# Will this change to a Trainium2 kernel pass its check?

The kernel runs 3 model parts in a row (nemotron, olmoe, olmo) on the 8 cores of one Trainium2 chip. It is written with Tile and Bass and kept as a source tree under src/, which a build step joins into one file. The check builds it, runs it in the instruction-level simulator with the race detector on, and compares the outputs with a reference. The source before the change passes.

## The change

~~~diff
--- a/src/main.py
+++ b/src/main.py
@@ -76,9 +76,8 @@
     with L.block("all"):
         olmo.alloc_sent(L)
         olmo.attend(L)
-        first_moves = nemotron_finish.output_moves(first, second.x_nat)
-        store_on_rank0(L, [*first_moves, *olmoe_down.output_moves(second, B, L.xn[:])])
         olmo.project_and_add(L)
         olmo.feed_forward(L)
-        olmo.finish(L, (second.x_nat, second.theirs, second.y_rest, first.y_a, first.y_b))
+        moves = nemotron_finish.output_moves(first, second.x_nat) + olmoe_down.output_moves(second, B, L.xn[:])
+        olmo.finish(L, lambda: store_on_rank0(L, moves), (second.x_nat, second.theirs, second.y_rest, first.y_a, first.y_b))
 
--- a/src/olmo/stages.py
+++ b/src/olmo/stages.py
@@ -3,7 +3,7 @@
 from src.common.hw import BF16, CORES, F32, LN_EXP, SILU
 from src.common.layer import Layer
 from src.common.matmul import keep_warm
-from src.common.order import settle
+from src.common.order import landed, settle
 from src.olmo import loads
 from src.olmo.attention import (
     denominators, keys_transpose, normalise, open_scores, open_values, scores, send_mix, softmax, weighted_values,
@@ -110,8 +110,10 @@
     down(L, range(3, FH))
     clear_gap(L)
     finish_down(L)
-def finish(L, stored):
+def finish(L, store, stored):
     L.xchg.scatter([(L.z_all[:], L.z_mine[:])], "R (k p) (S f) -> S (R p) k f", {"p": ZP})
+    landed(L.nc.sync, [L.z_mine])
+    store()
     first_residual_rows(L)
     settle(L.nc.gpsimd, (L.ss_mine, L.a_mine, L.b_mine, L.z_mine))
     keep_warm(L, WARM_Z)
--- a/src/olmoe/overflow.py
+++ b/src/olmoe/overflow.py
@@ -13,7 +13,7 @@
     L.over = L.consts.tile([T, DT], BF16, "over")
     nc.gpsimd.memset(L.over[:], 0.0)
     most = nc.values_load(L.top_count[0:1, 0:1], min_val=0, max_val=T)
-    with tc.If(most > 4):
+    with tc.If(most > CAP):
         overflow_body(L)
     nc.scalar.preload_act_table_set(LN_EXP)
 def overflow_body(L):
~~~

## Review

The change moves the rank 0 stores into finish, behind the scatter of z_mine and a landed on it, and changes the overflow threshold from 4 to CAP. The question for this call is what src/olmoe/overflow.py guards with the condition and which assumptions the body makes about the count.

~~~text
$ cat -n src/olmoe/overflow.py | sed -n '1,80p'
1	import concourse.bass as bass
2	from src.common.arena import Slots
3	from src.common.evacuate import times_columns, times_rows
4	from src.common.hw import ACT, ALU, BF16, CORES, F32, LN_EXP
5	from src.common.matmul import accumulate, transpose_into
6	from src.common.norm import inverse_root, sum_squares
7	from src.common.stream import by_partition
8	from src.olmoe.config import CAP, D, DT, F, KT, T, TEAM, XC, XT
9	from src.olmoe.plan import OVER_STAGE
10	from src.olmoe.qkv import rows_of
11	def overflow(L):
12	    nc, tc = L.nc, L.tc
13	    L.over = L.consts.tile([T, DT], BF16, "over")
14	    nc.gpsimd.memset(L.over[:], 0.0)
15	    most = nc.values_load(L.top_count[0:1, 0:1], min_val=0, max_val=T)
16	    with tc.If(most > 4):
17	        overflow_body(L)
18	    nc.scalar.preload_act_table_set(LN_EXP)
19	def overflow_body(L):
20	    a = L.over_a
21	    hT = transposed_rows(L)
22	    junk = L.arena.tile([T, D], BF16, "over_junk", OVER_STAGE[0])
23	    rstd = a.tile([T, 1], F32, "over_rstd")
24	    sum_squares(L, junk[:], L.x2[:], rstd[:])
25	    inverse_root(L, rstd[:], rstd[:], 1.0 / D)
26	    gate = a.tile([T, XC], F32, "over_gate")
27	    L.nc.vector.scalar_tensor_tensor(
28	        out=gate[:], in0=L.slot[:, XT:], scalar=float(CAP), in1=L.gates[:, XT:],
29	        op0=ALU.is_ge, op1=ALU.mult,
30	    )
31	    times_rows(L, gate[:], gate[:], rstd[:])
32	    stage = Slots(L.arena, OVER_STAGE)
33	    team = a.tile([128, TEAM, 4, T], BF16, "over_team")
34	    hidT = a.tile([128, 4, T], BF16, "over_hidT")
35	    every = L.over_b.tile([128, CORES, F], BF16, "over_every")
36	    act, hid = L.over_c.tile([T, F], F32, "over_act"), L.over_c.tile([T, F], BF16, "over_hid")
37	    ps_o = L.ps([T, DT], ring="y")
38	    for e in range(XC):
39	        hidden_rows(L, e, hT, stage, rstd, gate, act, hid)
40	        transpose_into(L, hidT[:], [hid[:, i::4] for i in range(4)])
41	        with L.xchg.block("overflow", [every], sems=1):
42	            L.xchg.gather([(every[:], hidT[:].rearrange("p k t -> p (k t)"))])
43	        down_rows(L, e, every, team, stage, ps_o)
44	    L.nc.vector.tensor_copy(out=L.over[:], in_=ps_o[:])
45	def transposed_rows(L):
46	    hT = L.over_a.tile([128, KT, T], BF16, "over_hT")
47	    for n in range(4):
48	        ps = L.ps([128, 4, T])
49	        for i in range(4):
50	            accumulate(L, ps[:, i], [(L.x2[:, rows_of(*divmod(4 * n + i, 8))], L.ident[:])])
51	        times_columns(L, hT[:, 4 * n : 4 * n + 4], ps[:], L.gm[:, 4 * n : 4 * n + 4])
52	    return hT
53	def hidden_rows(L, e, hT, stage, rstd, gate, act, hid):
54	    pair = []
55	    for name in ("w_gate", "w_up"):
56	        ps = L.ps([T, F])
57	        for n in range(4):
58	            c, h = divmod(n, 2)
59	            w = stage.tile([128, 4, F], BF16, "over_w")
60	            src = L.ins[name][e].rearrange("(c p h j) f -> c h p j f", c=2, h=2, j=4)[c, h]
61	            L.stream.load_now(w[:], src)
62	            accumulate(L, ps[:], [(hT[:, 4 * n + j], w[:, j]) for j in range(4)], start=n == 0, stop=n == 3)
63	        pair.append(ps)
64	    L.nc.scalar.activation(out=act[:], in_=pair[0][:], func=ACT.Silu, scale=rstd[:])
65	    L.nc.vector.scalar_tensor_tensor(
66	        out=hid[:], in0=pair[1][:], scalar=gate[:, e : e + 1], in1=act[:],
67	        op0=ALU.mult, op1=ALU.mult,
68	    )
69	def down_rows(L, e, every, team, stage, ps_o):
70	    L.nc.scalar.copy(
71	        out=team[:].rearrange("p r k t -> p r (k t)"),
72	        in_=every[:, bass.ds(L.program.pid_act // TEAM * TEAM, TEAM)],
73	    )
74	    for r in range(TEAM):
75	        w = stage.tile([128, 4, DT], BF16, "over_w")
76	        L.stream.load_now(w[:], by_partition(L.ins["w_down"][XC * r + e], 4))
77	        accumulate(
78	            L, ps_o[:], [(team[:, r, i], w[:, i]) for i in range(4)],
79	            start=(e == 0 and r == 0), stop=(e == XC - 1 and r == TEAM - 1),
80	        )
~~~

The previous lines left open what CAP is. The question for this call is where CAP is defined, which value it has, and which lines of src/ use it as the bound on rows per expert.

~~~text
$ grep -rnE '\bCAP\b|top_count' src
src/olmoe/down.py:5:from src.olmoe.config import CAP, DT, T, TEAM, XC, XT
src/olmoe/down.py:28:    rows, dn = slice(0, CAP * (XC - 1)), dns[r % 2]
src/olmoe/down.py:36:    s = slice(CAP * (XC - 1), CAP * XC)
src/olmoe/down.py:51:            s = slice(CAP * x, CAP * (x + 1))
src/olmoe/down.py:53:                ps[s, :], lhsT=L.hid_all[:, r, 128 * i + CAP * x : 128 * i + CAP * (x + 1)],
src/olmoe/experts.py:5:from src.olmoe.config import BEHIND, CAP, D, DT, F, HALF, KH, T, TEAM, XC
src/olmoe/experts.py:13:        L.hT = L.placed_all([128, 4, XC * CAP], BF16, "hT", 4)
src/olmoe/experts.py:39:            s, split = slice(CAP * e, CAP * (e + 1)), n == 1 and e == XC - 1
src/olmoe/experts.py:53:    most, last = slice(0, CAP * (XC - 1)), slice(CAP * (XC - 1), CAP * XC)
src/olmoe/routing.py:4:from src.olmoe.config import CAP, T, TEAM, X, XC, XT
src/olmoe/routing.py:19:    take = L.early.tile([T, n, CAP], BF16, "take")
src/olmoe/routing.py:21:        out=take[:], in0=over_last(slot[:], CAP), in1=over_middle(L.iota[:], n), op=ALU.is_equal
src/olmoe/routing.py:24:    L.take = L.consts.tile([T, XC * CAP], BF16, "take_own")
src/olmoe/routing.py:26:    L.take_f = L.consts.tile([T, XC * CAP], F32, "take_f")
src/olmoe/routing.py:44:        p = slice(e * CAP, (e + 1) * CAP)
src/olmoe/routing.py:56:    L.top_count = L.consts.tile([1, 1], I32, "top_count")
src/olmoe/routing.py:57:    nc.vector.tensor_reduce(out=L.top_count[:], in_=count[:], axis=AX.X, op=ALU.max)
src/olmoe/config.py:15:CAP = 32
src/olmoe/overflow.py:8:from src.olmoe.config import CAP, D, DT, F, KT, T, TEAM, XC, XT
src/olmoe/overflow.py:15:    most = nc.values_load(L.top_count[0:1, 0:1], min_val=0, max_val=T)
src/olmoe/overflow.py:28:        out=gate[:], in0=L.slot[:, XT:], scalar=float(CAP), in1=L.gates[:, XT:],
src/olmoe/constants.py:7:from src.olmoe.config import CAP, D, EPS, KT, T, TEAM, TR, X, XC, XT
src/olmoe/constants.py:16:    L.iota = sb.tile([128, CAP], F32, "iota")
src/olmoe/constants.py:18:        L.iota[:], pattern=[[1, CAP]], base=0, channel_multiplier=0,
~~~

CAP is 32 in src/olmoe/config.py line 15. The change edits finish in src/olmo/stages.py, whose remaining lines were not in the diff. The question for this call is what that file imports and what attend does in order.

~~~text
$ cat -n src/olmo/stages.py | sed -n '1,80p'
1	from src.common.arena import Slots
2	from src.common.constants import cleared
3	from src.common.hw import BF16, CORES, F32, LN_EXP, SILU
4	from src.common.layer import Layer
5	from src.common.matmul import keep_warm
6	from src.common.order import settle
7	from src.olmo import loads
8	from src.olmo.attention import (
9	    denominators, keys_transpose, normalise, open_scores, open_values, scores, send_mix, softmax, weighted_values,
10	)
11	from src.olmo.config import (
12	    B, DC, EARLY, FH, GP, HL, NG, NL, NR, NT, PARTS, ROW, ROWS, ROWS2, WARM_A, WARM_B, WARM_K, WARM_X, WARM_Z,
13	    ZP,
14	)
15	from src.olmo.constants import build_attention_constants, build_gains, build_rotation, build_row_selector
16	from src.olmo.finish import (
17	    clear_gap, first_residual_rows, second_residual, send_to_rank0, settle_on_sp, sum_partials,
18	)
19	from src.olmo.mlp import down, finish_down, gate_up, open_mlp, silu_product, transpose_hidden
20	from src.olmo.oproj import first_residual, output_projection, residual_on_pe
21	from src.olmo.plan import KEY_RING, PLAN
22	from src.olmo.qkv import (
23	    norm_factors, place_v, project_qk, project_v, rotate_qk, send_square_sums, sum_x, transpose_x,
24	)
25	def open_layer(program):
26	    L = Layer(program, "olmo", 2, PLAN)
27	    L.v_dram = L.nc.dram_tensor("v_new_rows", [B, NL], BF16)
28	    L.key_ring = Slots(L.arena, KEY_RING)
29	    L.kt = {}
30	    return L
31	def prepare(L):
32	    L.stream.load_small("rows", loads.rows(L))
33	    L.nc.scalar.preload_act_table_set(LN_EXP)
34	    build_attention_constants(L)
35	def prepare_on_pe(L):
36	    build_rotation(L)
37	    build_gains(L)
38	    build_row_selector(L)
39	def alloc_sent(L):
40	    L.a_mine = L.small.tile([B, NL], BF16, "a_mine")
41	    L.b_mine = L.small.tile([B, ROW], F32, "b_mine")
42	    L.d_mine = L.placed([B, ROW], F32, "d_mine")
43	    L.ss_m = cleared(L.nc, L.placed([ROWS2, 1], F32, "ss_m"), 1.0)
44	    L.junk = L.placed_all([B, 128], BF16, "junk", 2)
45	def alloc_received(L):
46	    L.x_halves = L.placed([B, CORES, 4 * 128], BF16, "x_halves")
47	    L.ss_all = L.placed([CORES, ROWS + B], F32, "ss_all")
48	    return [L.x_halves, L.ss_all]
49	def transpose_keys(L, groups):
50	    for g in groups:
51	        L.kt[g] = keys_transpose(L, g)
52	def project(L):
53	    transpose_keys(L, range(EARLY - 1))
54	    open_scores(L)
55	    transpose_keys(L, [EARLY - 1])
56	    keep_warm(L, WARM_K)
57	    transpose_x(L)
58	    project_qk(L)
59	    sum_x(L)
60	    send_square_sums(L)
61	    rotate_qk(L)
62	    project_v(L)
63	def attend(L):
64	    place_v(L)
65	    for rnd in range(NR):
66	        for g in range(max(NT * rnd, EARLY), NT * (rnd + 1)):
67	            transpose_keys(L, [g])
68	            if g == NG - 2:
69	                norm_factors(L)
70	        if rnd == NR - 1:
71	            for s in range(NR):
72	                scores(L, s, 4)
73	        for bank in range(4):
74	            scores(L, rnd, bank)
75	    L.stream.load("w_o_gate_up", loads.w_o_gate_up(L))
76	    softmax(L)
77	    open_values(L)
78	    first = PARTS[0][1] * HL // GP
79	    for g in range(NG):
80	        weighted_values(L, g)
~~~

Hazards to follow: the moved stores read tiles whose memory later stages may reuse, the sync engine blocks on z_mine, and over depends on the overflow body. The tiles named by placed take their offsets from PLAN, imported in src/olmo/stages.py line 21 from src/olmo/plan.py. The question for this call is which offsets the third layer's tiles have, among them xn.

~~~text
$ cat -n src/olmo/plan.py | sed -n '1,80p'
1	from src.common.arena import bytes_of, PAGE, PAGES, Plan, STRIP_B, STRIP_C, STRIP_D
2	from src.common.exchange import Shared
3	from src.common.hw import BF16, CORES, F32, KIB
4	from src.olmo.config import B, NL, ROW, ROWS, ROWS2, ZP
5	QKV = [PAGES[p] for p in (16, 17, 18)]
6	KEYS = [PAGES[p] for p in (19, 20, 21, 12, 9, 10)]
7	VALUES = [PAGES[p] for p in (11, 0, 1, 2, 3, 4)]
8	CONSTS = PAGES[13] - STRIP_C - bytes_of([CORES, ROWS + B], F32)
9	PLACES = {
10	    "x_halves": PAGES[5], "xn": PAGES[5] + 8256,
11	    "ss_all": STRIP_C + CONSTS,
12	    "a_all": PAGES[5], "b_all": PAGES[5] + 4096, "z_all": PAGES[6],
13	    "xt": PAGES[5] + 12736,
14	    "d_all": STRIP_D, "d_mine": STRIP_D + 2080, "ss_m": STRIP_D + 2624, "junk0": STRIP_D + 2656,
15	    "junk1": STRIP_D + 2912,
16	    "wo": QKV[0],
17	    "g0": KEYS[0], "g1": KEYS[1], "g2": KEYS[2], "g3": KEYS[3],
18	    "u0": KEYS[4], "u1": KEYS[5], "u2": QKV[1], "u3": QKV[2],
19	    "d00": VALUES[0], "d02": VALUES[1], "d10": VALUES[2], "d12": VALUES[3],
20	    "d130": VALUES[3] + PAGE // 2, "d131": VALUES[3] + PAGE // 2 + PAGE // 4,
21	    "x1n": VALUES[4], "res": VALUES[5], "sg": VALUES[5] + PAGE // 2,
22	}
23	PLACES |= {name: at for name, at in zip(("wq", "wk", "wv"), QKV)}
24	PLACES |= {f"k{n}": KEYS[n // 2] + PAGE // 2 * (n % 2) for n in range(12)}
25	PLACES |= {f"v{n}": VALUES[n // 2] + PAGE // 2 * (n % 2) for n in range(12)}
26	AREAS = {
27	    "consts": (STRIP_C, CONSTS),
28	    "small": (STRIP_B, PAGES[12] - STRIP_B),
29	    "work": (PAGES[7] + 4 * KIB, 12 * KIB),
30	    "mlp": (PAGES[13] + 14 * KIB, 8 * KIB),
31	}
32	KEY_RING = [PAGES[13], PAGES[13] + 14 * KIB, PAGES[13] + 18 * KIB, PAGES[7] + 4 * KIB, PAGES[8], PAGES[8] + 4 * KIB]
33	KEY_RING += [PLACES[f"k{n}"] for n in range(6)]
34	BANKS = {"main": (5, 6, 7, 3, 4), "tp": (0, 1, 2)}
35	BLOCKS = {
36	    "all": (5, {
37	        "a_all": Shared([B, CORES, NL], BF16),
38	        "b_all": Shared([B, CORES, ROW], F32), "z_all": Shared([128, B // ZP, NL], BF16),
39	        "d_all": Shared([ROWS2, CORES // 2, ROW], F32, clear=True),
40	    }),
41	}
42	PLAN = Plan(PLACES, AREAS, BANKS, warm="tp", blocks=BLOCKS)
~~~

The overflow body uses OVER_STAGE from src/olmoe/plan.py, and the second layer's tiles are placed from the same file by likely the same scheme. The question for this call is which offsets those tiles have.

~~~text
$ cat -n src/olmoe/plan.py | sed -n '1,80p'
1	from src.common.arena import PAGES, Plan, SBUF_BYTES, STRIP_A, STRIP_B, STRIP_C, STRIP_D
2	from src.common.exchange import Shared
3	from src.common.hw import BF16, CORES, F32, KIB
4	from src.olmoe.config import D, DT, F, T, TEAM, XT
5	ATTENTION = {"wq": PAGES[6], "wk": PAGES[7], "wv": PAGES[8], "wo": PAGES[9]}
6	FIRST = {("w_gate", e): PAGES[p] for e, p in enumerate((10, 11, 0, 1))}
7	FIRST |= {("w_up", e): PAGES[p] for e, p in enumerate((2, 3, 4, 5))}
8	SECOND = {("w_gate", e): PAGES[p] for e, p in enumerate((16, 17, 18, 9))}
9	SECOND |= {("w_up", e): PAGES[p] for e, p in enumerate((19, 20, 21, 12))}
10	HALVES = (FIRST, SECOND)
11	DOWN = [PAGES[6] + 4 * KIB, PAGES[7], PAGES[8], PAGES[8] + 4 * KIB]
12	DOWN_EARLY = len(DOWN)
13	DOWN += [page + 4 * KIB * half for page in FIRST.values() for half in range(2)][: XT - DOWN_EARLY]
14	LATE = PAGES[13]
15	PLACES = {
16	    "parts": STRIP_C + 4608, "x2": STRIP_C + 8704, "st_every": STRIP_C + 4096,
17	    "x_nat": LATE + 9984,
18	    "xT": LATE, "x2_rows": LATE,
19	    "sq_junk": LATE + 14 * KIB, "part": LATE + 14 * KIB,
20	    "hT0": LATE, "hT1": LATE + KIB, "hT2": LATE + 2 * KIB, "hT3": LATE + 3 * KIB,
21	    "sq_junk2": LATE + 14 * KIB, "act": LATE + 14 * KIB, "hid": LATE + 16 * KIB, "hidT": LATE + 17 * KIB,
22	    "x2_cols": LATE + 18 * KIB, "dn0": LATE + 19 * KIB, "dn1": LATE + 20 * KIB,
23	    "hid_all": PAGES[6], "last_rows": PAGES[7] + 4 * KIB, "last_by_token": PAGES[7] + 5 * KIB,
24	    "mine": LATE + 22 * KIB, "theirs": LATE + 23 * KIB,
25	}
26	PLACES |= ATTENTION
27	AREAS = {
28	    "early": (PAGES[19], SBUF_BYTES - PAGES[19]),
29	    "consts": (STRIP_B, PAGES[12] - STRIP_B),
30	    "over_a": (LATE + 14 * KIB, 10 * KIB), "over_b": (STRIP_C, 8704), "over_c": (STRIP_D, SBUF_BYTES - STRIP_D),
31	}
32	BLOCKS = {
33	    "rows": (7, {
34	        "st_every": Shared([2 * CORES, T], F32), "parts": Shared([128, D], BF16), "x2": Shared([T, D], BF16),
35	    }),
36	    "hidden": (5, {"hid_all": Shared([128, TEAM, F], BF16), "theirs": Shared([T, DT], BF16, clear=True)}),
37	}
38	OVER_STAGE = (PAGES[6], PAGES[7] + 4 * KIB, STRIP_A)
39	BANKS = {"main": (0, 1, 2, 5, 6), "y": (3, 4), "warm": (7,)}
40	PLAN = Plan(PLACES, AREAS, BANKS, warm="warm", blocks=BLOCKS)
~~~

The moves read x_nat, xn, theirs, y_rest, y_a and y_b. The question for this call is which lines of src/ name these tiles, as writers or readers.

~~~text
$ grep -rnE '\bxn\b|x_nat|\.theirs|y_rest|\by_a\b|\by_b\b' src
src/main.py:38:    then.x_nat = then.placed([T, D], BF16, "x_nat")
src/main.py:39:    with L.block("sum", [then.x_nat]):
src/main.py:44:        nemotron.narrow(L, then.x_nat, lambda: olmoe.prepare_on_pe(then))
src/main.py:79:        first_moves = nemotron_finish.output_moves(first, second.x_nat)
src/main.py:80:        store_on_rank0(L, [*first_moves, *olmoe_down.output_moves(second, B, L.xn[:])])
src/main.py:83:        olmo.finish(L, (second.x_nat, second.theirs, second.y_rest, first.y_a, first.y_b))
src/nemotron/finish.py:75:    L.y_a = L.nc.dram_tensor("y_rest_a", [TA, GROUP], BF16)
src/nemotron/finish.py:76:    L.y_b = L.nc.dram_tensor("y_rest_b", [TB, D], BF16)
src/nemotron/finish.py:77:    return [L.y_a[:, :], L.y_b[:, :]]
src/nemotron/finish.py:90:        moves.append((lambda r, a=a: L.y_a[CORES * a + r : CORES * a + r + 1, :], rows[p : p + 1, 2 * GROUP :]))
src/nemotron/finish.py:95:            at = lambda r, b=b, cols=cols: L.y_b[CORES * b + r : CORES * b + r + 1, cols]
src/nemotron/finish.py:97:    L.xchg.collect_rows(moves, [L.y_a[:, :], L.y_b[:, :]])
src/nemotron/finish.py:99:    return [(L.out[0:TA, 0 : 2 * GROUP], x[:]), (L.out[0:TA, 2 * GROUP :], L.y_a[:, :]), (L.out[TA:T, :], L.y_b[:, :])]
src/olmoe/down.py:62:    L.y_rest = L.nc.dram_tensor("y_rest", [T - taken, TEAM - 1, DT], BF16)
src/olmoe/down.py:63:    return [L.y_rest[:, :, :]]
src/olmoe/down.py:66:    L.xchg.pairs(L.theirs[rows], L.mine[rows], TEAM, [L.theirs[:]])
src/olmoe/down.py:69:        plus(L, L.theirs[rows], L.mine[rows], L.theirs[rows])
src/olmoe/down.py:71:    place = lambda r: L.y_rest[:, r - 1, :]
src/olmoe/down.py:72:    L.xchg.collect([Piece(place, L.theirs[taken:], [L.y_rest[:, :, :]], range(1, TEAM))])
src/olmoe/down.py:74:    rest = L.y_rest[:, :, :].rearrange("t m f -> t (m f)")
src/olmoe/down.py:75:    return [(L.out[0:taken, :], x), (L.out[taken:, 0:DT], L.theirs[taken:]), (L.out[taken:, DT:], rest)]
src/olmoe/plan.py:17:    "x_nat": LATE + 9984,
src/olmoe/qkv.py:15:    own, rows = slice(KH * c, KH * (c + 1)), [L.x_nat[:, rows_of(c, j)] for j in range(KH)]
src/olmoe/qkv.py:16:    transpose_into(L, L.xT[:, own], rows, per_bank=4, factors=L.ga[:, own], ring="y", arrived=L.x_nat)
src/olmoe/qkv.py:18:    one = sum_squares(L, L.sq_junk[:, cols], L.x_nat[:, cols], L.sq[:, c : c + 1])
src/olmoe/qkv.py:19:    L.xchg.received(one, L.x_nat)
src/olmoe/oproj.py:20:        accumulate(L, ps[:], [(flat(L.own_rows[:]), L.x_nat[:, cols])], stop=False)
src/olmo/plan.py:10:    "x_halves": PAGES[5], "xn": PAGES[5] + 8256,
src/olmo/finish.py:12:        x = L.xn[:, 1024 * n : 1024 * (n + 1)].rearrange("b (r n) -> b r n", r=4)
src/olmo/finish.py:58:    settle(L.nc.sync, (L.hidt[1], L.z_all, L.junk[0], L.gains, L.xn, *stored))
src/olmo/qkv.py:20:    L.xn = L.placed([B, D], BF16, "xn")
src/olmo/qkv.py:21:    L.xchg.received(plus(L, L.xn[:], *halves_of_x(L)), L.x_halves)
src/olmo/oproj.py:38:        terms = [(L.xn[:, mlp_columns(c)], L.ident[:B, :B])]
~~~

The plans place x_nat at PAGES[13] plus 9984, theirs at PAGES[13] plus 23 KiB, xn at PAGES[5] plus 8256 and z_all at PAGES[6]; src/olmo/finish.py line 58 names xn and the stored tuple on sync. The question for this call is what PAGES, PAGE and the strips are in src/common/arena.py, to decide the overlaps of these tiles.

~~~text
$ cat -n src/common/arena.py | sed -n '1,80p'
1	from collections import namedtuple
2	from concourse import mybir
3	from src.common.hw import KIB
4	SBUF_BYTES = 212864
5	PAGE = 8 * KIB
6	FIXED = 0
7	STRIP_A, STRIP_B, STRIP_C, STRIP_D = 52224, 107520, 121856, 209664
8	PAGES = [
9	    start + PAGE * n
10	    for start, count in ((3 * KIB, 6), (58368, 6), (113664, 1), (135936, 9))
11	    for n in range(count)
12	]
13	_ENDS = sorted([FIXED, STRIP_A, STRIP_B, STRIP_C, STRIP_D, *PAGES]) + [SBUF_BYTES]
14	assert all(hi - lo == PAGE for lo, hi in zip(_ENDS, _ENDS[1:]) if lo in PAGES)
15	BANK = 2 * KIB
16	BANKS = 8
17	Plan = namedtuple("Plan", "places areas banks warm blocks")
18	def bytes_of(shape, dtype):
19	    free = mybir.dt.size(dtype)
20	    for n in shape[1:]:
21	        free *= n
22	    return -(-free // 32) * 32
23	class Arena:
24	    def __init__(self, tc, stack):
25	        self.sbuf = stack.enter_context(tc.tile_pool(name="arena", bufs=1))
26	        self.psum = stack.enter_context(tc.psum_pool(name="banks", bufs=1))
27	        self.spans = {}
28	        self.pinned = {}
29	    def tile(self, shape, dtype, name, at):
30	        end = at + bytes_of(shape, dtype)
31	        assert 0 <= at and end <= SBUF_BYTES, f"{name}: bytes {at} .. {end} are outside the arena"
32	        for other, (lo, hi) in self.pinned.items():
33	            assert end <= lo or hi <= at, f"{name} lies on {other}, which other cores may still write"
34	        tile = self.sbuf.tile(shape, dtype, name=name, offset=at)
35	        self.spans[tile[:].tensor.name] = (at, end)
36	        return tile
37	    def bank(self, k, shape, dtype, name):
38	        assert 0 <= k < BANKS and bytes_of(shape, dtype) <= BANK, f"{name} does not fit in bank {k}"
39	        return self.psum.tile(shape, dtype, name=name, offset=BANK * k)
40	    def pin(self, tiles):
41	        for tile in tiles:
42	            name = tile[:].tensor.name
43	            self.pinned[name] = self.spans[name]
44	    def unpin(self, tiles):
45	        for tile in tiles:
46	            del self.pinned[tile[:].tensor.name]
47	class Area:
48	    def __init__(self, arena, start, size):
49	        self.arena, self.next, self.end = arena, start, start + size
50	    def tile(self, shape, dtype, name):
51	        at, self.next = self.next, self.next + bytes_of(shape, dtype)
52	        assert self.next <= self.end, f"{name}: the area is {self.next - self.end} bytes too small"
53	        return self.arena.tile(shape, dtype, name, at)
54	class Slots:
55	    def __init__(self, arena, places):
56	        self.arena, self.places, self.turn = arena, places, 0
57	    def tile(self, shape, dtype, name):
58	        at = self.places[self.turn % len(self.places)]
59	        self.turn += 1
60	        return self.arena.tile(shape, dtype, name, at)
61	class BankRings:
62	    def __init__(self, arena, rings):
63	        self.arena, self.rings = arena, rings
64	        self.turn = dict.fromkeys(rings, 0)
65	    def tile(self, shape, dtype, name, ring):
66	        banks = self.rings[ring]
67	        k = banks[self.turn[ring] % len(banks)]
68	        self.turn[ring] += 1
69	        return self.arena.bank(k, shape, dtype, name)
~~~

The sizes in the plans depend on constants of the layer configurations. The question for this call is which values B, D, NL, ROW, ROWS2, ZP and the other constants have in src/olmo/config.py.

~~~text
$ grep -rnE '^[A-Z].*=' src/olmo/config.py
2:B = 48
3:D = 2048
4:DC = D // 128
5:BC = 4
6:HL = 2
7:HD = 128
8:S = 256
9:NL = HL * HD
10:FL = 1024
11:FB = FL // 128
12:FH = FB // 2
13:HC = FL // 2
14:BF = 2
15:PAIRS = B * HL
16:GP = 8
17:NG = PAIRS // GP
18:SG = 128 // GP
19:NJ = S // SG
20:NJ1 = NJ + 1
21:EPS = 1e-06
22:NT = 4
23:NR = NG // NT
24:EARLY = 5
25:PARTS = ((0, 32), (32, B))
26:ROWS = 128
27:ROW = NL // 2 + 2
28:ROWS2 = 64 + B
29:ZP = 16
30:WARM_A, WARM_B, WARM_Z = 18, 31, 3
31:WARM_K, WARM_X = 5, 3
~~~

The constants of the second layer, among them T, XT, XC and TEAM, were not in the earlier lines. The question for this call is which values src/olmoe/config.py gives them.

~~~text
$ cat -n src/olmoe/config.py | sed -n '1,50p'
1	from src.common.hw import CORES, EIGHT_WAY
2	T = 128
3	D = 2048
4	DC = D // CORES
5	TR = T // CORES
6	HL = 2
7	HD = 128
8	X = 32
9	XC = X // CORES
10	TEAM = 4
11	XT = XC * TEAM
12	BEHIND = 4
13	DT = D // TEAM
14	F = 512
15	CAP = 32
16	KT = D // 128
17	HALF = D // 2
18	KH = KT // 2
19	EPS = 1e-05
20	def input_shard_spec():
21	    return {
22	        "w_q": (None, EIGHT_WAY),
23	        "w_k": (None, EIGHT_WAY),
24	        "w_v": (None, EIGHT_WAY),
25	        "w_o": (EIGHT_WAY, None),
26	        "g_qn": (EIGHT_WAY,),
27	        "g_kn": (EIGHT_WAY,),
28	        "w_gate": (EIGHT_WAY, None, None),
29	        "w_up": (EIGHT_WAY, None, None),
30	        "w_down": ("core_a", None, ("core_b", "hbm")),
31	    }
~~~

From those lines PAGES[13] is 135936, x_nat is 145920 to 150016, theirs is 159488 to 160512, xn is 52288 to 56384, the mlp area is 150272 to 158464 and z_all starts at 58368, so these do not overlap. The question for this call is how slot and top_count are computed in src/olmoe/routing.py, and if the count compares with CAP exactly.

~~~text
$ cat -n src/olmoe/routing.py | sed -n '1,70p'
1	from src.common.hw import ALU, AX, BF16, F32, I32
2	from src.common.matmul import accumulate, transpose_into
3	from src.common.spread import over_last, over_middle
4	from src.olmoe.config import CAP, T, TEAM, X, XC, XT
5	def taken(L, out, gates):
6	    L.nc.vector.tensor_scalar(out=out, in0=gates, scalar1=0.0, scalar2=None, op0=ALU.not_equal)
7	def assign_slots(L):
8	    nc, n = L.nc, XT + XC
9	    mask = L.early.tile([T, n], BF16, "mask")
10	    taken(L, mask[:], L.gates[:])
11	    ps = L.ps([T, n])
12	    accumulate(L, ps[:], [(L.before[:], mask[:])])
13	    slot = L.consts.tile([T, n], F32, "slot")
14	    nc.vector.scalar_tensor_tensor(
15	        out=slot[:], in0=ps[:], scalar=1.0, in1=mask[:], op0=ALU.add, op1=ALU.mult
16	    )
17	    nc.vector.tensor_scalar(out=slot[:], in0=slot[:], scalar1=-1.0, scalar2=None, op0=ALU.add)
18	    L.slot = slot
19	    take = L.early.tile([T, n, CAP], BF16, "take")
20	    nc.vector.tensor_tensor(
21	        out=take[:], in0=over_last(slot[:], CAP), in1=over_middle(L.iota[:], n), op=ALU.is_equal
22	    )
23	    own = take[:, XT:].rearrange("p x s -> p (x s)")
24	    L.take = L.consts.tile([T, XC * CAP], BF16, "take_own")
25	    nc.vector.tensor_copy(out=L.take[:], in_=own)
26	    L.take_f = L.consts.tile([T, XC * CAP], F32, "take_f")
27	    nc.vector.tensor_copy(out=L.take_f[:], in_=own)
28	    L.take_all = take
29	def slots_on_partitions(L):
30	    L.put = L.consts.tile([128, TEAM, T], BF16, "put")
31	    flat = L.take_all[:].rearrange("p x s -> p (x s)")
32	    transpose_into(L, L.put[:], [flat[:, r * 128 : (r + 1) * 128] for r in range(TEAM)])
33	def slot_scales(L):
34	    nc = L.nc
35	    cols = L.consts.tile([T, XC + 1], F32, "slot_cols")
36	    nc.vector.tensor_copy(out=cols[:, 0:XC], in_=L.gates[:, XT:])
37	    nc.vector.tensor_copy(out=cols[:, XC : XC + 1], in_=L.rstd2[:])
38	    ps = L.ps([128, XC + 1])
39	    accumulate(L, ps[:], [(L.take_f[:], cols[:])])
40	    L.r_slot = L.consts.tile([128, 1], F32, "r_slot")
41	    nc.vector.tensor_copy(out=L.r_slot[:], in_=ps[:, XC : XC + 1])
42	    L.gr_slot = L.consts.tile([128, 1], F32, "gr_slot")
43	    for e in range(XC):
44	        p = slice(e * CAP, (e + 1) * CAP)
45	        nc.vector.tensor_tensor(out=L.gr_slot[p], in0=ps[p, e : e + 1], in1=L.r_slot[p], op=ALU.mult)
46	def count_tokens(L):
47	    nc = L.nc
48	    mask = L.early.tile([16, 8 * X], BF16, "count_mask")
49	    taken(L, mask[:], L.rows["gates"][:])
50	    ps = L.ps([1, 8 * X])
51	    accumulate(L, ps[:], [(L.ones[0:16, 0:1], mask[:])])
52	    count = L.early.tile([1, X], F32, "count")
53	    nc.vector.tensor_reduce(
54	        out=count[:], in_=ps[:].rearrange("o (j x) -> o x j", j=8), axis=AX.X, op=ALU.add
55	    )
56	    L.top_count = L.consts.tile([1, 1], I32, "top_count")
57	    nc.vector.tensor_reduce(out=L.top_count[:], in_=count[:], axis=AX.X, op=ALU.max)
~~~

slot counts from 0 over all tokens and top_count is the largest count of nonzero gates of any one expert, so if L.before is strictly lower the condition above CAP is true when some slot reaches 32. L.before decides whether slot is exclusive, and any user of L.over or of tiles that overflow_body writes would depend on the skipped body. The question for this call is which lines of src/ name before, over and the overflow areas.

~~~text
$ grep -rnE '\bbefore\b|\.over\b|over_[abc]|overflow|count_tokens|load_now' src
src/main.py:18:from src.olmoe.overflow import overflow
src/main.py:45:def run_olmoe(before, L, then):
src/main.py:46:    with L.block("rows", nemotron_finish.alloc_rest(before), dram=nemotron_finish.open_output(before)):
src/main.py:47:        nemotron.narrow_rest(before)
src/main.py:51:        nemotron.send_rest(before)
src/main.py:52:        L.rowsel = before.sel_a
src/main.py:55:        nemotron_finish.sum_rest(before)
src/main.py:59:        nemotron_finish.collect_output(before)
src/main.py:60:    overflow(L)
src/common/stream.py:23:                before = count.get(k, 0)
src/common/stream.py:25:                    self.nc.sync.wait_ge(self.lanes[k], before)
src/common/stream.py:27:                count[k] = before + 16
src/common/stream.py:46:    def load_now(self, out, src):
src/olmoe/stages.py:11:from src.olmoe.routing import assign_slots, count_tokens, slot_scales, slots_on_partitions
src/olmoe/stages.py:50:    count_tokens(L)
src/olmoe/down.py:12:    add_to(L, ps_y, L.ident[:], L.over)
src/olmoe/routing.py:12:    accumulate(L, ps[:], [(L.before[:], mask[:])])
src/olmoe/routing.py:46:def count_tokens(L):
src/olmoe/overflow.py:11:def overflow(L):
src/olmoe/overflow.py:13:    L.over = L.consts.tile([T, DT], BF16, "over")
src/olmoe/overflow.py:14:    nc.gpsimd.memset(L.over[:], 0.0)
src/olmoe/overflow.py:17:        overflow_body(L)
src/olmoe/overflow.py:19:def overflow_body(L):
src/olmoe/overflow.py:20:    a = L.over_a
src/olmoe/overflow.py:35:    every = L.over_b.tile([128, CORES, F], BF16, "over_every")
src/olmoe/overflow.py:36:    act, hid = L.over_c.tile([T, F], F32, "over_act"), L.over_c.tile([T, F], BF16, "over_hid")
src/olmoe/overflow.py:41:        with L.xchg.block("overflow", [every], sems=1):
src/olmoe/overflow.py:44:    L.nc.vector.tensor_copy(out=L.over[:], in_=ps_o[:])
src/olmoe/overflow.py:46:    hT = L.over_a.tile([128, KT, T], BF16, "over_hT")
src/olmoe/overflow.py:61:            L.stream.load_now(w[:], src)
src/olmoe/overflow.py:76:        L.stream.load_now(w[:], by_partition(L.ins["w_down"][XC * r + e], 4))
src/olmoe/constants.py:14:    L.before = sb.tile([128, 128], BF16, "before")
src/olmoe/constants.py:15:    select(nc, L.before[:], ones[:], [[1, 128]], ALU.is_gt, mult=-1)
src/olmoe/plan.py:30:    "over_a": (LATE + 14 * KIB, 10 * KIB), "over_b": (STRIP_C, 8704), "over_c": (STRIP_D, SBUF_BYTES - STRIP_D),
~~~

L.before is strict by is_gt in src/olmoe/constants.py line 15. The landed call on sync must wait for the writer of z_mine; src/olmo/stages.py line 19 imports finish_down from src/olmo/mlp.py. The question for this call is which lines write z_mine and under which signal finished names it.

~~~text
$ cat -n src/olmo/mlp.py | sed -n '1,60p'
1	from src.common.byhand import ByHand
2	from src.common.evacuate import copy_out, engine_of, times
3	from src.common.hw import ACT, BF16, F32
4	from src.common.matmul import accumulate, transpose_into
5	from src.olmo.config import B, BF, D, DC, FH, HC
6	def open_mlp(L):
7	    L.hid = [L.mlp.tile([B, HC], BF16, f"hid{k}") for k in range(2)]
8	    L.hidt = [L.mlp.tile([128, FH, B], BF16, f"hidt{k}") for k in range(2)]
9	    L.z_mine = L.mlp.tile([B, D], BF16, "z_mine")
10	    L.ps_gu = [L.ps([128, HC], F32, "ps_gu") for _ in range(2)]
11	def gate_up(L, half, chunks):
12	    cols = slice(HC * half, HC * (half + 1))
13	    for c in chunks:
14	        for row, w in ((0, L.wg), (64, L.wu)):
15	            out = L.ps_gu[half][row : row + B, :]
16	            accumulate(L, out, [(L.x1t[:, c, :], w[c][:, cols])], start=c == 0, stop=c == DC - 1)
17	def silu_product(L, half):
18	    ps = L.ps_gu[half]
19	    sg = L.sg[:, half, :]
20	    L.nc.scalar.activation(sg, ps[:B, :], ACT.Silu)
21	    times(L, L.hid[half][:], sg, ps[64 : 64 + B, :])
22	def hidden_columns(f):
23	    return slice(128 * BF * (f // BF) + f % BF, 128 * BF * (f // BF + 1), BF)
24	def transpose_hidden(L, half):
25	    blocks = [L.hid[half][:, hidden_columns(f)] for f in range(FH)]
26	    transpose_into(L, L.hidt[half][:], blocks, ident=L.ident[:B, :B], ring="tp", turn=half + 1)
27	def down_block(L, half, f, q):
28	    for n in range(2):
29	        last = accumulate(
30	            L, L.ps_z[n][q][64 * n : 64 * n + B, :], [(L.hidt[half][:, f, :], L.wd[half][f][n][q])],
31	            start=half == f == 0, stop=half == 1 and f == FH - 1,
32	        )
33	    return last
34	def down(L, blocks):
35	    if blocks[0] == 0:
36	        L.ps_z = [[L.ps([128, 512], F32, "ps_z") for q in range(2)] for n in range(2)]
37	    for f in blocks:
38	        for q in range(2):
39	            down_block(L, 0, f, q)
40	def finish_down(L):
41	    with ByHand(L, "finish_down", ("summed", "packed")) as hand:
42	        for f in range(FH):
43	            for q in range(2):
44	                last = down_block(L, 1, f, q)
45	                if f == FH - 1:
46	                    hand.signal(last, "summed")
47	        hand.finished("summed", [L.hidt[1], *L.wd_tiles[1]])
48	        for n in range(2):
49	            for q in range(2):
50	                at = 1024 * n + 512 * q
51	                pack = lambda: copy_out(L, n, L.z_mine[:, at : at + 512], L.ps_z[n][q][64 * n : 64 * n + B, :])
52	                hand.relay(engine_of(L, n), "summed", q + 1, pack, "packed")
53	        hand.finished("packed", [L.z_mine, *L.ps_z[0], *L.ps_z[1]])
~~~

z_mine lies in the mlp area and hand.finished names it packed in src/olmo/mlp.py line 53. The question for this call is what the check reports for the changed kernel.

## Verdict

1. The change moves store_on_rank0 from behind attend into finish, behind the scatter and a landed on z_mine, and raises the overflow threshold from 4 to CAP, 32 (config.py line 15).
2. Overflow: slot counts from 0, since before uses is_gt; take matches iota 0 to 31 and the body's gate uses slot >= 32. top_count is the largest count of nonzero gates of any one expert, so most > 32 fits. over is cleared before the branch. Equality of the count on all cores is likely, as the gates rows were not traced.
3. Memory: xn is 52288 to 56384; b_all ends at 48128 + 8*130*4 = 52288, z_all starts at 58368. x_nat is 145920 to 150016; mlp starts at 150272. theirs is 159488 to 160512; PAGES[16] starts at 160512. The listed places and areas of the third layer leave the sources alone. y_a, y_b and y_rest are separate DRAM tensors.
4. Order on sync: landed waits for finish_down's packed signal, which does not depend on sync's later work. The scatter is issued first; gpsimd's settle of z_mine then likely waits for the landed on sync alone. No cycle appears.
5. src/olmo/finish.py line 58 still settles xn and the stored tuple on sync. The library's tracking behind landed and settle was not opened, so a refusal or race there remains open but weighs little. The heaviest risk, reuse of the sources, comes out closed by the addresses.

Forecast: passes.

## The check

~~~text
tile_stack_nemotron_olmoe_olmo.py: 51 modules, 2809 lines
Relative error of output 0 in the simulator: 6.282e-03
Relative error of output 1 in the simulator: 7.238e-03
Relative error of output 2 in the simulator: 8.944e-03
1 passed
~~~

## What the pass rests on

The check passed, and the address gap between x_nat, which ends at 150016, and the mlp area, which starts at 150272, is the buffer choice under the late stores. The question for this call is how lib/concourse/tile.py treats a tile allocated at an offset over an older tile that is still read later.

~~~text
$ grep -rnE 'overlap|waiting for tile slot|after (it was )?releas|released' lib/concourse/tile.py
(library or docs, not printed)
~~~

The arena places each tile with the pool's offset argument (src/common/arena.py line 34). The question for this call is where lib/concourse names offset in tile allocation and a release.

~~~text
$ grep -rnE 'offset: int \| None|tile_release|release_tile|def release|implicit.*release|deadlock' lib/concourse
(library or docs, not printed)
~~~

The grep in tile.py did not show the rule for overlapping tiles; the one over lib/concourse pointed to the tile stub tile_rust.pyi at lines 128 and 174. The question for this call is what that stub says of offset and of the release of a tile.

~~~text
$ cat -n lib/concourse/tile_rust.pyi | sed -n '110,186p'
(library or docs, not printed)
~~~

The stub lines may state the offset without the moment of release. The question for this call is what the pages under docs/ say of tiles that overlap by offset, of release and of slots.

~~~text
$ grep -rnE 'offset=|overlapping tile|tile slot|wait.*release|release.*wait' docs
(library or docs, not printed)
~~~

The stub did not show the release rule; the docs grep pointed to docs/trainium-docs/programming-models/02-tile.md, lines 48 to 65, where Tile holds back the first write of an SBUF or PSUM tile placed with offset= until any older tile already written there is no longer used; auto_bufs sets such offsets aside. The question for this call is what happens to an older tile that is still used after the overlapping tile's first write.

~~~text
$ cat -n docs/trainium-docs/programming-models/02-tile.md | sed -n '46,66p'
(library or docs, not printed)
~~~

The docs page answers that, unless auto_bufs picks the addresses, an SBUF or PSUM tile placed with offset= is first written only after all use of older tiles already written there is over. x_nat ends at 150016 and mlp starts at 150272. The question for this call is if the kernel still builds when mlp starts 1 KiB lower.

The placement of the mlp area above x_nat keeps the late store's source apart from hid0, the first tile that open_mlp takes. With the area at PAGES[13] + 13 KiB, 149248, hid0 shares bytes up to 150016 with x_nat. Its first write in silu_product then waits for the last use of x_nat, the stores and settle on sync, which stand behind the landed on z_mine. z_mine is computed from hid through the down projection, so the waits close a cycle and Tile's scheduler should refuse the kernel at the build.

~~~diff
--- a/src/olmo/plan.py
+++ b/src/olmo/plan.py
@@ -27,7 +27,7 @@
     "consts": (STRIP_C, CONSTS),
     "small": (STRIP_B, PAGES[12] - STRIP_B),
     "work": (PAGES[7] + 4 * KIB, 12 * KIB),
-    "mlp": (PAGES[13] + 14 * KIB, 8 * KIB),
+    "mlp": (PAGES[13] + 13 * KIB, 8 * KIB),
 }
 KEY_RING = [PAGES[13], PAGES[13] + 14 * KIB, PAGES[13] + 18 * KIB, PAGES[7] + 4 * KIB, PAGES[8], PAGES[8] + 4 * KIB]
 KEY_RING += [PLACES[f"k{n}"] for n in range(6)]
~~~

deadlock at the build: Tile's scheduler likely reports that hid0 waits for the tile slot of x_nat, whose last users on sync wait behind z_mine. The simulator does not start.

~~~text
tile_stack_nemotron_olmoe_olmo.py: 51 modules, 2809 lines
E   concourse.bass_interp.DeadlockException: Deadlock detected!
E   Tile hid0_4856 (needed by I-4896, InstTensorTensor from src/common/evacuate.py:16) is waiting for a slot of tag 'offset=149248 bytes=1024 bufs=1 align_bytes=32' of pool 'arena' (bufs=1); live tiles on the bytes of that tag's free slots: x_nat_1145.
E   If tiles on the same bytes must be live at the same time, give one of them other bytes, for example with offset= or a larger ring window.
Core 0 deadlocked waiting for tile slot hid0_4856 (space=SB, bytes=131072, tag=Some("offset=149248 bytes=1024 bufs=1 align_bytes=32_arena_95")) in I-4896
(cores stuck: [0]; every core's waits and its program are in check.log)
1 failed
~~~

## Why

The passing run fits this mechanism: hid0's bytes are clear of x_nat, so its first write need not wait for sync's late uses of x_nat. In src/olmoe/plan.py x_nat starts at 145920 and, at 4096 bytes, ends at 150016; the mlp area in src/olmo/plan.py starts at 150272. With that area 1 KiB lower, the build stopped in a scheduler deadlock: hid0 waited for a slot on bytes where x_nat was live. The run does not isolate the moved stores, because line 58 of src/olmo/finish.py also settles x_nat on sync. Neither run isolates the landed on z_mine or the threshold CAP. In these runs, the kernel passed with hid0 placed clear of x_nat, which sync still uses late, and failed at the build with hid0 placed on its bytes.

Read before the verdict: src/olmoe/overflow.py:1-80, src/olmo/stages.py:1-80, src/olmo/plan.py:1-80, src/olmoe/plan.py:1-80, src/common/arena.py:1-80, src/olmoe/config.py:1-50, src/olmoe/routing.py:1-70, src/olmo/mlp.py:1-60.
